# Will this change to a Trainium2 kernel pass its check?

The kernel runs 3 model parts in a row (ditl, mixerb, mamba370) on the 8 cores of one Trainium2 chip. It is written with Tile and Bass and kept as a source tree under src/, which a build step joins into one file. The check builds it, runs it in the instruction-level simulator with the race detector on, and compares the outputs with a reference. The source before the change passes.

## The change

~~~diff
--- a/src/common/mlp.py
+++ b/src/common/mlp.py
@@ -37,7 +37,7 @@
             src = out[:, 0 : len(tiles) * N].rearrange("p (f r t) -> p f r t", f=len(tiles), r=8)
             part, first = parts[tiles[0] // 4], tiles[0] % 4
             dst = part[:, :, first : first + len(tiles), :].rearrange("p r f t -> p f r t")
-            lane = (dve, act)[i % 2]
+            lane = (dve, act)[bank % 2]
             lane.after(ready)
             m_copy = lane.up(nc.vector.tensor_copy(dst, src) if lane is dve else nc.scalar.copy(dst, src))
             sec.free(m_copy, part)
--- a/src/ditl/ffn.py
+++ b/src/ditl/ffn.py
@@ -13,7 +13,7 @@
         _up(prog, sec, half)
 def down(prog, half, step):
     with prog.section(f"ffn_down_{half}{step}") as sec:
-        _down(prog, sec, half, None, DOWN[2 * step : 2 * step + 2])
+        _down(prog, sec, half, None, DOWN[step : step + 1])
 def _up(prog, sec, half):
     sb, h2, hid, root = prog.sb, prog.sb("h2_all_" + half), prog.sb("hid_" + half), prog.sb("root_all_" + half)
     idle.table(prog, "gelu")
--- a/src/ditl/loads.py
+++ b/src/ditl/loads.py
@@ -22,7 +22,7 @@
     parts = [(mod[:, i : i + 1024], w[:, 2048 + i : 3072 + i]) for i in range(0, 4096, 1024)]
     down = ins["ditl_w_down"]
     mats = [matrix(sb(n), ins["ditl_" + n][:, :], run=1024) for n in ("w_o", "w_up")]
-    return [(mod, parts)] + mats + [matrix(sb("w_dn_0"), down[0:256, :])], [matrix(sb("w_dn_1"), down[256:512, :], run=1024)]
+    return [(mod, parts)] + mats + [matrix(sb(f"w_dn_{i}"), down[256 * i : 256 * i + 256, :]) for i in range(2)]
 def sliced(prog):
     sb, ins, pid = prog.sb, prog.ins, prog.rank["pool"]
     own = [(sb("xo")[32 * i : 32 * i + 32, :], ins["ditl_x"][bass.ds(pid * 32 + 256 * i, 32), :]) for i in range(2)]
--- a/src/mamba370/config.py
+++ b/src/mamba370/config.py
@@ -11,6 +11,6 @@
 DT_BIAS, A_LOG, SKIP = 0, 4, 8
 ENTER_BANK, DT_BANK, TALL, RUN = 0, 2, 16, 32
 U_BANKS, GATE_BANK, DECAY_BANKS, CONV_BANKS = (3, 4, 3, 4), 7, (5, 6), (0, 1)
-LINK_BANK, TURN_BANK, MIX_BANKS = 6, 4, (7, 2)
-OUT, SS_BANK, SUM_BANKS = ((0, (0, 1)), (1, (2, 3)), (5, (4, 5)), (3, (6, 7))), 4, (2, 3)
+LINK_BANK, TURN_BANK, MIX_BANKS = 3, 4, (7, 2)
+OUT, SS_BANK, SUM_BANKS = ((0, (0, 1)), (1, (2, 3)), (6, (4, 5)), (5, (6, 7))), 4, (2, 3)
 
--- a/src/mamba370/plan.py
+++ b/src/mamba370/plan.py
@@ -11,8 +11,8 @@
             decay.mask(prog, h)
         idle.keep_warm(prog, sec, GATE_BANK, 5)
         proj.dt(prog, sec)
+        proj.gate(prog, 0)
         m_tall = norm.tall(prog, sec)
-        proj.gate(prog, 0)
         gates = proj.gate(prog, 1)
         softplus = decay.exponent(prog, sec, m_tall)
         m_dt, m_a = decay.dt(prog, softplus)
--- a/src/mixerb/fold.py
+++ b/src/mixerb/fold.py
@@ -13,7 +13,7 @@
                 inst = nc.tensor.matmul(shift[:, m : m + 1], w[:, ft, m * 128 : (m + 1) * 128], bias16[:, ft : ft + 1], start=ft == 0, stop=ft == FT - 1)
         dve.after(pe.up(inst))
         if block == 0:
-            idle.keep_warm(prog, sec, WARM_BANK, 3)
+            idle.keep_warm(prog, sec, WARM_BANK, 5)
         for ft in range(FT):
             gain = col[:, G_C[block] + ft : G_C[block] + ft + 1]
             m = dve.up(nc.vector.tensor_scalar(w[:, ft, :], w[:, ft, :], gain, None, ALU.mult))
--- a/src/schedule.py
+++ b/src/schedule.py
@@ -36,14 +36,16 @@
         fold.scale(prog, 0)
         fold.add_up(prog, 0)
         mixer.mix(prog, 0, sb("y0_all_b"))
+        ffn.down(prog, "a", 0)
         mixer_sums.begin(prog, 0, sb("y0_b")[:, 0:6, :])
+        gains.spread(prog, 1)
+        ffn.down(prog, "a", 1)
         mamba_setup.diagonals(prog)
-        gains.spread(prog, 1)
-        ffn.down(prog, "a", 0)
         mixer.add(prog, 0, "x2", sb("x2_own"))
         load_last(prog)
         fold.scale(prog, 1)
-        ffn.down(prog, "a", 1)
+        for step in (2, 3):
+            ffn.down(prog, "a", step)
         fold.add_up(prog, 1)
         exchange.let_pass("x2_all")
         exchange.scatter_parts("part_a")
@@ -64,7 +66,7 @@
         exchange.settle("sp", ["w_in", "w_om", "cd1", "cu1", "td1", "vec_b"])
         mamba.finish(prog)
 def load_ditl(prog):
-    prog.stream.run("loads_ditl", ditl_loads.rest(prog)[0], after=prog.sb("mod_all_a"))
+    prog.stream.run("loads_ditl", ditl_loads.rest(prog), after=prog.sb("mod_all_a"))
 def load_own(prog):
     vec = prog.sb("vec_b")
     prog.read_rank("pool")
@@ -73,7 +75,7 @@
 def load_down(prog):
     vec = prog.sb("vec_b")
     vectors = vector_rows(vec, mixerb_loads.vectors(prog.ins)) + mamba_loads.vectors(prog, vec)
-    loads = ditl_loads.rest(prog)[1] + [(vec, vectors)] + mixerb_loads.rows(prog) + mixerb_loads.block(prog, 0, run=1024)[0:3]
+    loads = [(vec, vectors)] + mixerb_loads.rows(prog) + mixerb_loads.block(prog, 0, run=1024)[0:3]
     prog.stream.run("loads_down", loads, after=prog.sb("h2_all_b"))
 def load_later(prog):
     loads = mixerb_loads.block(prog, 0)[3:] + mamba_loads.heads(prog) + mixerb_loads.block(prog, 1)[0:3]
~~~

## Review

The change moves the ffn_down sections, the w_dn loads, PSUM bank choices in mamba370 and the engine choice in src/common/mlp.py. The bank changes of mamba370 need the section order. This look at src/mamba370/plan.py asks which sections run in which order and what they wait on.

~~~text
$ cat -n src/mamba370/plan.py | sed -n '1,62p'
1	from src.common import idle
2	from src.mamba370 import conv, decay, mixing, norm, out, proj
3	from src.mamba370.config import DECAY_BANKS, GATE_BANK, GET, HEADS, PUT, VAL
4	def share_stats(prog):
5	    norm.stats(prog)
6	    prog.exchange.gather("rms", prog.sb("rms_mine"))
7	def run(prog):
8	    sb, act, dve = prog.sb, prog.act, prog.dve
9	    with prog.section("mamba") as sec:
10	        for h in (0, 1):
11	            decay.mask(prog, h)
12	        idle.keep_warm(prog, sec, GATE_BANK, 5)
13	        proj.dt(prog, sec)
14	        m_tall = norm.tall(prog, sec)
15	        proj.gate(prog, 0)
16	        gates = proj.gate(prog, 1)
17	        softplus = decay.exponent(prog, sec, m_tall)
18	        m_dt, m_a = decay.dt(prog, softplus)
19	        u = {GET: proj.u_tile(prog, GET)}
20	        m_neg = decay.runs(prog, sec, m_a)
21	        spread = [decay.spread(prog, sec, h) for h in (0, 1)]
22	        fades = [decay.fade(prog, 0, spread[0], m_neg), decay.fade(prog, 1, spread[1])]
23	        gu = proj.scale_gates(prog, gates)
24	        ub = {GET: proj.scale_u(prog, GET, u[GET])}
25	        u[PUT] = proj.u_tile(prog, PUT)
26	        ub[PUT] = proj.scale_u(prog, PUT, u[PUT])
27	        for h, tile in ((2, GET), (3, PUT)):
28	            decay.mask(prog, h, fades[h - 2])
29	            fades.append(decay.fade(prog, h, decay.spread(prog, sec, h)))
30	            both = conv.convolve(prog, tile, ub[tile])
31	        idle.table(prog, "silu")
32	        get_put = conv.silu(prog, GET, both)
33	        for tile in (VAL, VAL + 1):
34	            u[tile] = proj.u_tile(prog, tile, ub[tile - 2])
35	            ub[tile] = proj.scale_u(prog, tile, u[tile])
36	        linked = mixing.link(prog, get_put, fades[3])
37	        for tile in (VAL, VAL + 1):
38	            both = conv.convolve(prog, tile, ub[tile])
39	        m_sg = conv.silu_gates(prog, gu)
40	        values = conv.silu(prog, VAL, both)
41	        turned = mixing.turn_values(prog, values)
42	        mixing.skips(prog, gu, m_neg)
43	        idle.keep_warm(prog, sec, DECAY_BANKS[0], 2)
44	        lf = [mixing.weights(prog, h, linked, fades[h]) for h in range(HEADS)]
45	        m_vdt = mixing.values(prog, turned, m_dt)
46	        mixed = [mixing.heads(prog, i, lf[2 * i + 1], m_vdt) for i in range(2)]
47	        gated, squares = zip(*(mixing.gate(prog, i, mixed[i], m_sg) for i in range(2)))
48	        idle.keep_warm(prog, sec, DECAY_BANKS[0], 1)
49	        out.parts(prog, sec, gated, squares)
50	        idle.table(prog, "exp")
51	        work = [sb(n) for n in ("ub", "gu", "uc", "sg", "dt_pre", "dt_low", "dt", "a", "rate", "neg_run",
52	                                "fade", "lf", "vdt", "m2", "sqm", "diag", "ident", "rms_all")]
53	        for lane in prog.lanes:
54	            sec.hold(lane, *work)
55	        for lane in (act, dve):
56	            sec.hold(lane, *prog.banks.pairs)
57	    prog.exchange.scatter_parts("partu")
58	def finish(prog):
59	    out.finish(prog)
60	    for half in ("_0", "_1"):
61	        prog.exchange.gather("y2" + half, prog.sb("y2_row" + half))
62	    out.store(prog)
~~~

The printed lines show mamba as one hand-ordered section. This grep in docs asks where the rules of tile_critical and done are described.

~~~text
$ grep -rnE 'tile_critical|critical section|done=' docs
(library or docs, not printed)
~~~

The order in src/mamba370/plan.py puts proj.gate(0) after norm.tall at line 15; the change puts it before. This look at src/mamba370/proj.py asks which waits guard dt, gate and u banks.

~~~text
$ cat -n src/mamba370/proj.py | sed -n '1,33p'
1	from concourse import mybir
2	from src.common.elementwise import across
3	from src.mamba370.config import DT_BANK, GATE_BANK, HEADS, KT, T, U_BANKS, W_DT, W_GATE, W_U
4	from src.mamba370.norm import root
5	ALU = mybir.AluOpType
6	def dt(prog, sec):
7	    nc, sb, pe = prog.nc, prog.sb, prog.pe
8	    y, w, out = sb("y1_all"), sb("w_in"), prog.banks.f32(DT_BANK)
9	    for j in range(2):
10	        for q in range(4):
11	            for ft in range(KT):
12	                nc.tensor.matmul(out[32 * q : 32 * q + 32, j * HEADS : (j + 1) * HEADS], y[:, 4 * j + q, ft, :], w[:, ft, W_DT : W_DT + HEADS],
13	                                 start=ft == 0, stop=ft == KT - 1)
14	    sec.hold(pe, y, w)
15	def channels(prog, out, first):
16	    nc, pe, y, w = prog.nc, prog.pe, prog.sb("y1_all"), prog.sb("w_in")
17	    for ft in range(KT):
18	        inst = nc.tensor.matmul(out, w[:, ft, first : first + 128], y[:, :, ft, :], start=ft == 0, stop=ft == KT - 1)
19	    return pe.up(inst)
20	def u_tile(prog, tile, *free):
21	    prog.pe.after(*free)
22	    return channels(prog, prog.banks.f32(U_BANKS[tile])[:, 0:T], W_U[tile])
23	def gate(prog, i):
24	    return channels(prog, prog.banks.f32(GATE_BANK)[:, i * T : (i + 1) * T], W_GATE + 128 * i)
25	def scale_u(prog, tile, ready):
26	    nc, sb, dve = prog.nc, prog.sb, prog.dve
27	    dve.after(ready)
28	    return dve.up(nc.vector.tensor_tensor(sb("ub")[:, tile, 3 : 3 + T], prog.banks.f32(U_BANKS[tile])[:, 0:T], root(prog), ALU.mult))
29	def scale_gates(prog, ready):
30	    nc, sb, dve = prog.nc, prog.sb, prog.dve
31	    dve.after(ready)
32	    src = prog.banks.f32(GATE_BANK)[:, 0 : 2 * T].rearrange("p (i t) -> p i t", i=2)
33	    return dve.up(nc.vector.tensor_tensor(sb("gu")[:], src, across(root(prog), 2), ALU.mult))
~~~

The plan calls norm.tall between dt and gate. This look at src/mamba370/norm.py asks which bank tall writes and what waits it places on the engines, which gate(0) might have relied on.

~~~text
$ cat -n src/mamba370/norm.py | sed -n '1,20p'
1	from concourse import mybir
2	from src.common.own_norm import deviation, squares
3	from src.mamba370.config import A_LOG, DT_BANK, ENTER_BANK, EPS, HEADS, SOURCE, TALL
4	def stats(prog):
5	    nc, sb, y1 = prog.nc, prog.sb, prog.sb("y1")
6	    with prog.section("mamba_enter") as sec:
7	        m = squares(prog, sec, y1[:])
8	        sec.free(m, y1)
9	        deviation(prog, sec, sb("rms_mine"), SOURCE, EPS, ENTER_BANK, m)
10	        m = prog.act.up(nc.scalar.activation(sb("rate")[:], sb("heads")[:, A_LOG : A_LOG + HEADS], mybir.ActivationFunctionType.Exp))
11	        sec.free(m, sb("rate"), sb("heads"))
12	def root(prog):
13	    return prog.sb("rms_all")[:].rearrange("p r t -> p (r t)")
14	def tall(prog, sec):
15	    nc, sb, pe = prog.nc, prog.sb, prog.pe
16	    out = prog.banks.f32(DT_BANK)
17	    for j in range(2):
18	        inst = nc.tensor.matmul(out[:, TALL + j : TALL + j + 1], root(prog)[0:1, j * 128 : (j + 1) * 128], sb("one")[:], start=True, stop=True)
19	    sec.hold(pe, sb("rms_all"), sb("one"))
20	    return pe.up(inst)
~~~

LINK_BANK moves from 6 to 3, and bank 3 is also in U_BANKS. This look at src/mamba370/mixing.py asks what link waits on before it writes its bank and who reads it.

~~~text
$ cat -n src/mamba370/mixing.py | sed -n '1,51p'
1	from concourse import mybir
2	from src.common.elementwise import along
3	from src.mamba370.config import GET, HEADS, LINK_BANK, MIX_BANKS, PUT, T, TURN_BANK, VAL
4	ALU, ACTF = mybir.AluOpType, mybir.ActivationFunctionType
5	def link(prog, *ready):
6	    nc, sb, pe = prog.nc, prog.sb, prog.pe
7	    uc, out = sb("uc"), prog.banks.f32(LINK_BANK)
8	    pe.after(*ready)
9	    nc.tensor.matmul(out[:, 0:T], uc[:, PUT, 0:128], uc[:, GET, :], start=True, stop=True)
10	    return pe.up(nc.tensor.matmul(out[:, T : T + 128], uc[:, PUT, 128:256], uc[:, GET, 128:256], start=True, stop=True))
11	def turn_values(prog, *ready):
12	    nc, sb, pe = prog.nc, prog.sb, prog.pe
13	    uc, bank = sb("uc"), prog.banks.b16(TURN_BANK)
14	    pe.after(*ready)
15	    for j in range(2):
16	        for i in range(2):
17	            inst = nc.tensor.transpose(bank[:, j * 256 + i * 128 : j * 256 + (i + 1) * 128], uc[:, VAL + i, j * 128 : (j + 1) * 128], sb("ident")[:])
18	    return pe.up(inst)
19	def values(prog, *ready):
20	    nc, sb, dve = prog.nc, prog.sb, prog.dve
21	    dve.after(*ready)
22	    for j in range(2):
23	        src = prog.banks.b16(TURN_BANK)[:, j * 256 : (j + 1) * 256].rearrange("p (h e) -> p h e", h=HEADS)
24	        dst = sb("vdt")[:, j, :].rearrange("p (h e) -> p h e", h=HEADS)
25	        m = dve.up(nc.vector.tensor_tensor(dst, src, along(sb("dt")[:, j, :], 64), ALU.mult))
26	    return m
27	def weights(prog, head, *ready):
28	    nc, sb, dve = prog.nc, prog.sb, prog.dve
29	    dve.after(*ready)
30	    return dve.up(nc.vector.tensor_tensor(sb("lf")[:, head, :], sb("fade")[:, head, :], prog.banks.f32(LINK_BANK)[:, 0:384], ALU.mult))
31	def skips(prog, *free):
32	    nc, sb = prog.nc, prog.sb
33	    prog.pe.after(*free)
34	    for i in range(2):
35	        nc.tensor.matmul(prog.banks.f32(MIX_BANKS[i])[:, 0:T], sb("diag")[:, 16 + i, :], sb("uc")[:, VAL + i, :], start=True, stop=True)
36	def heads(prog, i, *ready):
37	    nc, sb, pe = prog.nc, prog.sb, prog.pe
38	    out, vdt, lf = prog.banks.f32(MIX_BANKS[i]), sb("vdt"), sb("lf")
39	    pe.after(*ready)
40	    for h in (2 * i, 2 * i + 1):
41	        rows = slice(64 * (h % 2), 64 * (h % 2) + 64)
42	        nc.tensor.matmul(out[rows, 0:T], vdt[:, 0, h * 64 : (h + 1) * 64], lf[:, h, 0:T], start=False, stop=False, skip_group_check=True)
43	        inst = nc.tensor.matmul(out[rows, 128:T], vdt[:, 1, h * 64 : (h + 1) * 64], lf[:, h, T:384], start=False, stop=True, skip_group_check=True)
44	    return pe.up(inst)
45	def gate(prog, i, *ready):
46	    nc, sb, act, dve = prog.nc, prog.sb, prog.act, prog.dve
47	    m2 = sb("m2")
48	    dve.after(*ready)
49	    m = dve.up(nc.vector.tensor_tensor(m2[:, i, :], prog.banks.f32(MIX_BANKS[i])[:, 0:T], sb("sg")[:, i, :], ALU.mult))
50	    act.after(m)
51	    return m, act.up(nc.scalar.activation(sb("sqm")[:, i, :], m2[:, i, :], ACTF.Square))
~~~

The OUT banks move to 0, 1, 6 and 5. This look at src/mamba370/out.py asks what the output groups wait on.

~~~text
$ cat -n src/mamba370/out.py | sed -n '1,54p'
1	from concourse import mybir
2	from src.common import idle
3	from src.common.elementwise import across
4	from src.common.mlp import add_up, down_parts, rows_of
5	from src.common.norms import inverse_root
6	from src.mamba370.config import EPS, FT, OUT, OWN, SS_BANK, SUM_BANKS, T
7	ALU = mybir.AluOpType
8	CHANNELS = 2048
9	ROW_BANKS = (0, 4)
10	def parts(prog, sec, gated, squares):
11	    nc, sb, pe, act = prog.nc, prog.sb, prog.pe, prog.act
12	    both, ss = prog.both("partu"), prog.banks.f32(SS_BANK)[:, 0:T]
13	    def sum_squares():
14	        pe.after(squares[-1])
15	        for i in range(2):
16	            inst = nc.tensor.matmul(ss, sb("ones")[:], sb("sqm")[:, i, :], start=i == 0, stop=i == 1)
17	        act.after(pe.up(inst))
18	        sec.free(act.up(nc.scalar.mul(both[0][:, :, 4, :], ss.rearrange("p (r t) -> p r t", r=8), 1.0 / CHANNELS)), both[0])
19	    down_parts(prog, sec, rows_of(sb("w_om")), sb("m2"), both, gated, OUT, midway=sum_squares)
20	    sec.hold(pe, sb("ones"), sb("w_om"))
21	def finish(prog):
22	    nc, sb, dve = prog.nc, prog.sb, prog.dve
23	    y1, rst, tmp = sb("y1"), sb("rst2"), sb("tmp2")
24	    half_of = FT // 2 * OWN
25	    banks = [prog.banks.f32(b) for b in SUM_BANKS]
26	    with prog.section("mamba_sum") as sec:
27	        idle.keep_warm(prog, sec, ROW_BANKS[1], 4)
28	        ready = [add_up(prog, sec, out[:, 0 : part.shape[2] * OWN], [part]) for out, part in zip(banks, prog.both("partu_all"))]
29	        ready[0] = inverse_root(prog, rst[:], banks[0][:, half_of : half_of + OWN], EPS, ready[0])
30	        for half in range(2):
31	            dve.after(ready[half])
32	            y2, tiles = sb(f"y2_{half}"), slice(4 * half, 4 * half + 4)
33	            dve.after(dve.up(nc.vector.tensor_tensor(tmp[:, tiles, :], banks[half][:, 0:half_of].rearrange("p (f t) -> p f t", f=4), across(rst[:], 4), ALU.mult)))
34	            for f, x in ((0, y1[:, 0:4, :]),) if half == 0 else ((4, y1[:, 4:6, :]), (6, y1[:, 0:2, :])):
35	                n_f = x.shape[1]
36	                m = dve.up(nc.vector.tensor_tensor(y2[:, f % 4 : f % 4 + n_f, :], tmp[:, f : f + n_f, :], x, ALU.add))
37	            turn(prog, sec, half, y2, m)
38	        sec.hold(prog.pe, sb("ident"))
39	        sec.hold(dve, y1, rst, tmp, prog.banks.pair(SUM_BANKS[0] // 2), prog.banks.pair(ROW_BANKS[1] // 2))
40	        sec.hold(prog.act, sb("eps"), rst, prog.banks.pair(SUM_BANKS[0] // 2), prog.banks.pair(ROW_BANKS[0] // 2))
41	def turn(prog, sec, half, y2, ready):
42	    nc, pe, out, rows = prog.nc, prog.pe, prog.banks.b16(ROW_BANKS[half])[0:OWN, 0:512], prog.sb(f"y2_row_{half}")
43	    pe.after(ready)
44	    for f in range(4):
45	        inst = nc.tensor.transpose(out[:, f * 128 : (f + 1) * 128], y2[:, f, :], prog.sb("ident")[:])
46	    m = pe.up(inst)
47	    sec.free(m, y2)
48	    lane = (prog.act, prog.dve)[half]
49	    lane.after(m)
50	    sec.free(lane.up(nc.vector.tensor_copy(rows[:], out) if half else nc.scalar.copy(rows[:], out)), rows)
51	def store(prog):
52	    for half, queue in enumerate((prog.nc.sync, prog.nc.scalar)):
53	        dst = prog.outs[2][:, half * 512 : (half + 1) * 512].rearrange("(r p) f -> p r f", p=OWN)
54	        queue.dma_start(out=dst, in_=prog.sb(f"y2_all_{half}")[:])
~~~

Banks 5 and 6 are DECAY_BANKS; plan.py lines 43 and 48 warm the first of them, bank 5. This look at src/mamba370/decay.py asks who writes and reads banks 5 and 6 and with which marks.

~~~text
$ cat -n src/mamba370/decay.py | sed -n '1,53p'
1	from concourse import mybir
2	from src.mamba370.config import DECAY_BANKS, DT_BANK, DT_BIAS, HEADS, RUN, TALL
3	ALU, ACTF = mybir.AluOpType, mybir.ActivationFunctionType
4	def exponent(prog, sec, ready):
5	    nc, sb, act, dve = prog.nc, prog.sb, prog.act, prog.dve
6	    pre, low, src, heads = sb("dt_pre"), sb("dt_low"), prog.banks.f32(DT_BANK), sb("heads")
7	    dve.after(ready)
8	    for j in range(2):
9	        m = dve.up(nc.vector.scalar_tensor_tensor(pre[:, j, :], src[:, j * HEADS : (j + 1) * HEADS], src[:, TALL + j : TALL + j + 1],
10	                                                  heads[:, DT_BIAS : DT_BIAS + HEADS], ALU.mult, ALU.add))
11	    dve.after(m)
12	    dve.after(dve.up(nc.vector.tensor_scalar(low[:], pre[:], -1.0, None, ALU.mult)))
13	    act.after(dve.up(nc.vector.tensor_tensor(low[:], low[:], pre[:], ALU.min)))
14	    act.after(act.up(nc.scalar.activation(low[:], low[:], ACTF.Exp)))
15	    sec.hold(dve, heads)
16	    return act.up(nc.scalar.activation(low[:], low[:], ACTF.Ln, bias=1.0))
17	def dt(prog, softplus):
18	    nc, sb, dve = prog.nc, prog.sb, prog.dve
19	    dts = sb("dt")
20	    dve.after(softplus)
21	    m_dt = dve.up(nc.vector.scalar_tensor_tensor(dts[:], sb("dt_pre")[:], 0.0, sb("dt_low")[:], ALU.max, ALU.add))
22	    dve.after(m_dt)
23	    return m_dt, dve.up(nc.vector.scalar_tensor_tensor(sb("a")[:], dts[:], -1.0, sb("rate")[:].unsqueeze(1).to_broadcast([128, 2, HEADS]), ALU.mult, ALU.mult))
24	def runs(prog, sec, ready):
25	    nc, sb, pe, dve = prog.nc, prog.sb, prog.pe, prog.dve
26	    out = prog.banks.f32(DT_BANK)[:, RUN : RUN + 2 * HEADS]
27	    pe.after(ready)
28	    m = pe.up(nc.tensor.matmul(out, sb("steps")[:, 0:128], sb("a")[:].rearrange("p j h -> p (j h)"), start=True, stop=True))
29	    sec.hold(pe, sb("a"), sb("steps"))
30	    dve.after(m)
31	    return dve.up(nc.vector.tensor_scalar(sb("neg_run")[:].rearrange("p j h -> p (j h)"), out, -1.0, None, ALU.mult))
32	def mask(prog, head, *bank_free):
33	    nc, sb = prog.nc, prog.sb
34	    prog.pe.after(*bank_free)
35	    out = prog.banks.f32(DECAY_BANKS[head % 2]).rearrange("p (b c) -> p b c", b=2)[:, :, 0:128]
36	    nc.tensor.matmul(out, sb("ident")[:], sb("mask")[:].unsqueeze(1).to_broadcast([128, 2, 128]), start=True, stop=False, skip_group_check=True)
37	def spread(prog, sec, head, *ready):
38	    nc, sb, pe = prog.nc, prog.sb, prog.pe
39	    a, step, out = sb("a"), sb("steps"), prog.banks.f32(DECAY_BANKS[head % 2])
40	    summand = lambda j: a[:, j, head : head + 1].to_broadcast([128, 128])
41	    pe.after(*ready)
42	    nc.tensor.matmul(out[:, 0:256], summand(0), step[:, 0:256], start=False, stop=False, skip_group_check=True)
43	    inst = nc.tensor.matmul(out[:, 128:384].rearrange("p (b t) -> p b t", b=2), summand(1), step[:, 0:128].unsqueeze(1).to_broadcast([128, 2, 128]),
44	                            start=False, stop=True, skip_group_check=True)
45	    sec.hold(pe, sb("mask"), sb("ident"))
46	    return pe.up(inst)
47	def fade(prog, head, *ready):
48	    nc, sb, act = prog.nc, prog.sb, prog.act
49	    src, out, neg = prog.banks.f32(DECAY_BANKS[head % 2]), sb("fade"), sb("neg_run")
50	    act.after(*ready)
51	    for j, cols in enumerate((slice(0, 256), slice(256, 384))):
52	        m = act.up(nc.scalar.activation(out[:, head, cols], src[:, cols], ACTF.Exp, bias=neg[:, j, head : head + 1]))
53	    return m
~~~

U_BANKS 3 and 4 are read by scale_u, whose mark goes to convolve. This look at src/mamba370/conv.py asks which engine reads what in the convolution and which marks return.

~~~text
$ cat -n src/mamba370/conv.py | sed -n '1,19p'
1	from concourse import mybir
2	from src.mamba370.config import CONV_BANKS, T
3	ACTF = mybir.ActivationFunctionType
4	def convolve(prog, tile, ready):
5	    nc, sb, pe = prog.nc, prog.sb, prog.pe
6	    out = prog.banks.f32(CONV_BANKS[tile // 2])[:, tile % 2 * T : (tile % 2 + 1) * T]
7	    pe.after(ready)
8	    for tap in range(4):
9	        inst = nc.tensor.matmul(out, sb("diag")[:, 4 * tile + tap, :], sb("ub")[:, tile, tap : tap + T], start=tap == 0, stop=tap == 3)
10	    return pe.up(inst)
11	def silu(prog, first, ready):
12	    nc, act = prog.nc, prog.act
13	    act.after(ready)
14	    dst = prog.sb("uc")[:, first : first + 2, :].rearrange("p i t -> p (i t)")
15	    return act.up(nc.scalar.activation(dst, prog.banks.f32(CONV_BANKS[first // 2]), ACTF.Silu))
16	def silu_gates(prog, ready):
17	    nc, sb, act = prog.nc, prog.sb, prog.act
18	    act.after(ready)
19	    return act.up(nc.scalar.activation(sb("sg")[:].rearrange("p i t -> p (i t)"), sb("gu")[:].rearrange("p i t -> p (i t)"), ACTF.Silu))
~~~

Link at mixing.py 7-10 writes its bank after get_put and fades[3]; scale_u(VAL) reads U_BANKS[VAL] by DVE with mark ub[VAL], for which the PE waits first at plan.py line 38, behind link. This look at src/mamba370/config.py asks whether VAL's bank is 3. The other hazards are the OUT banks and tall against gate.

~~~text
$ cat -n src/mamba370/config.py | sed -n '1,15p'
1	EPS = 1e-5
2	FT = 8
3	SOURCE = (0, 1, 2, 3, 4, 5, 0, 1)
4	KT = 6
5	T = 256
6	HEADS = 4
7	OWN = 32
8	GET, PUT, VAL = 0, 1, 2
9	W_U, W_GATE, W_DT = (128, 0, 256, 384), 512, 768
10	G_A, TAP_PG, TAP_VAL, G_O = 48, 56, 64, 72
11	DT_BIAS, A_LOG, SKIP = 0, 4, 8
12	ENTER_BANK, DT_BANK, TALL, RUN = 0, 2, 16, 32
13	U_BANKS, GATE_BANK, DECAY_BANKS, CONV_BANKS = (3, 4, 3, 4), 7, (5, 6), (0, 1)
14	LINK_BANK, TURN_BANK, MIX_BANKS = 6, 4, (7, 2)
15	OUT, SS_BANK, SUM_BANKS = ((0, (0, 1)), (1, (2, 3)), (5, (4, 5)), (3, (6, 7))), 4, (2, 3)
~~~

The docs grep pointed to the tile page, lines 118 to 160, for critical sections; this look asks whether Tile adds any wait inside a section body.

~~~text
$ cat -n docs/trainium-docs/programming-models/02-tile.md | sed -n '116,166p'
(library or docs, not printed)
~~~

Whether an unordered PSUM access is reported is open. This grep in docs asks where the race detector's rule is stated.

~~~text
$ grep -rnE '[Rr]ace detect|detect_race|race_detect|happens.before' docs
(library or docs, not printed)
~~~

Config lines 8 and 13 answer: VAL is 2 and its bank is 3. Tile adds no wait between instructions of a body, and each bank access is raw there. The grep pointed to memories/02-psum.md, lines 189 and 206; this look asks whether unordered accesses of two engines to one bank are reported.

~~~text
$ cat -n docs/trainium-docs/memories/02-psum.md | sed -n '180,215p'
(library or docs, not printed)
~~~

The psum page answers: unordered accesses of two engines to one bank and quadrant are reported, whatever their bytes. This check asks whether link on bank 3 races with the scale_u(VAL) read.

## Verdict

1. The change moves LINK_BANK from 6 to 3. In mamba370/config.py VAL is 2 and U_BANKS[2] is 3, so link shares a bank with u tile VAL.
2. DVE reads bank 3 in scale_u(VAL) (proj.py 28). Its mark ub[2] is first waited for by the PE in convolve at plan.py 38.
3. Link (plan.py 36, mixing.py 8-10) writes on the PE earlier, after get_put and fades[3], both ACT marks. get_put waits for the PE convolutions of GET and PUT, fades[3] for spread. u_tile(VAL+1) waits for ub[1]. None covers ub[2]. Before, bank 6 was last read by fade 3, which fades[3] guards.
4. A tile_critical body gets no internal waits from Tile, so PE write and DVE read are unordered: the hazard that weighs most, and it likely fires.
5. OUT banks 6 and 5: the PE has waited for fades[3], behind fades[2] on ACT. That hazard is closed.
6. Gate(0) before tall: same PE, banks 7 and 2; m_tall still follows dt. That hazard is closed.

Forecast: data race.

## The check

~~~text
tile_stack_ditl_mixerb_mamba370.py: 49 modules, 1925 lines
E   concourse.bass_interp.WorkerRaceCondition: Worker process crashed during simulation: 1 (exit code 1), 2 (exit code 1), 3 (exit code 1), 4 (exit code 1), 5 (exit code 1), 6 (exit code 1), 7 (exit code 1), 8 (exit code 1)
E   Worker 1 raised bass_rust.PsumBankConflict: PSUM bank conflict (core 0): PE WRITE(pair1) and the earlier DVE READ(pair1) both use PSUM bank 3, partitions 0-31, and nothing orders them: the earlier instruction is DVE instruction #192 and engine PE is only synchronized with DVE instructions through #191. Two engines may not access one 2048-byte PSUM bank within the same 32-partition quadrant at the same time, reads included and whether or not their bytes overlap (here partitions 0-127 on DVE and 0-127 on PE): the bank is one single-ported RAM per partition and the hardware does not arbitrate. On trn2 the NEFF runs to completion and NRT reports TRAINIUM_NC_ERROR_TYPE_PSUM_COLLISION (NRT_EXEC_COMPLETED_WITH_ERR, code 1004), a colliding read can return corrupted data and a colliding Activation or DVE write is mostly dropped; measured for every pairing of a PE write, an Activation read or write and a DVE read or write in one block, clean across quadrants and across banks. Order the two with a semaphore wait, or put them on different banks. (neuron-cc's scheduler fences such pairs, in a
E   Prior Instruction I-2599 : DVE TensorTensor wait:S[lane_pe]>=145 out=[dt.bfloat16@timed_kernel/ub_183_set+523:[[1040, 128], [1, 256]]] in=[dt.float32@pair1_set+512:[[1024, 128], [1, 256]], dt.float32@timed_kernel/rms_all_250_set:[[256, 128], [1, 256]]] op=AluOpType.mult  update:S[lane_dve]++1 layer=timed_kernel
E   Current Instruction I-2611 :  PE Matmult wait:S[lane_act]>=108 out=[dt.float32@pair1_set+512:[[1024, 128], [1, 256]]] in=[dt.bfloat16@timed_kernel/uc_216_set:[[1024, 128], [1, 256]], dt.bfloat16@timed_kernel/uc_216_set+256:[[1024, 128], [1, 128]]] start_tensor_calc=True stop_tensor_calc=True tile_size=(128, 128) tile_position=(0, 0)  layer=timed_kernel
E   Prior READ AP: PhysicalAccessPattern(ap=[[1024, 128], [1, 256]], offset=512, dtype=dt.float32, dynamic_ap_info=None, memref='pair1', memsetref='pair1_set', shape_register=None, bass_ap=None)
E   Current WRITE AP: PhysicalAccessPattern(ap=[[1024, 128], [1, 256]], offset=512, dtype=dt.float32, dynamic_ap_info=None, memref='pair1', memsetref='pair1_set', shape_register=None, bass_ap=None)
E   Prior Instruction Traceback:
E     File "test_sim_stack_ditl_mixerb_mamba370.py", line 1161, in test_tile_stack_ditl_mixerb_mamba370
E       _rtest()
E     File "test_sim_stack_ditl_mixerb_mamba370.py", line 867, in test_tile_stack_ditl_mixerb_mamba370
E       _ret = tile_stack_ditl_mixerb_mamba370_kernel(tc, ins, outs)
E     File "src/main.py:8, in tile_stack_ditl_mixerb_mamba370_kernel
E       schedule__run(tc, ins, outs)
E     File "src/schedule.py:63, in schedule__run
E       mamba370_plan__run(prog)
E     File "src/mamba370/plan.py:35, in mamba370_plan__run
E       ub[tile] = mamba370_proj__scale_u(prog, tile, u[tile])
E     File "src/mamba370/proj.py:28, in mamba370_proj__scale_u
E       return dve.up(nc.vector.tensor_tensor(sb("ub")[:, tile, 3 : 3 + mamba370_config__T], prog.banks.f32(mamba370_config__U_BANKS[tile])[:, 0:mamba370_config__T], mamba370_norm__root(prog), mamba370_proj__ALU.mult))
E   Current Instruction Traceback:
E     File "test_sim_stack_ditl_mixerb_mamba370.py", line 1161, in test_tile_stack_ditl_mixerb_mamba370
E       _rtest()
E     File "test_sim_stack_ditl_mixerb_mamba370.py", line 867, in test_tile_stack_ditl_mixerb_mamba370
E       _ret = tile_stack_ditl_mixerb_mamba370_kernel(tc, ins, outs)
E     File "src/main.py:8, in tile_stack_ditl_mixerb_mamba370_kernel
E       schedule__run(tc, ins, outs)
E     File "src/schedule.py:63, in schedule__run
E       mamba370_plan__run(prog)
E     File "src/mamba370/plan.py:36, in mamba370_plan__run
E       linked = mamba370_mixing__link(prog, get_put, fades[3])
E     File "src/mamba370/mixing.py:9, in mamba370_mixing__link
E       nc.tensor.matmul(out[:, 0:mamba370_config__T], uc[:, mamba370_config__PUT, 0:128], uc[:, mamba370_config__GET, :], start=True, stop=True)
E   (The other workers' errors are in this exception's `raised`, and on stderr.)
1 failed
~~~

## Finding the cause

The run answered yes: PE matmul at mixing.py 9 and DVE read at proj.py 28 conflict on bank 3, with PE synchronized only through DVE instruction 191. This patch asks whether link passes once the PE also waits for the mark ub[VAL].

The message names PsumBankConflict on pair1, bank 3: DVE instruction 192, the tensor_tensor of scale_u (proj.py 28, plan.py 35), reads the bank, and the matmul of link (mixing.py 9, plan.py 36) writes it, while PE is synchronized with DVE through 191. The change set LINK_BANK from 6 to 3, and U_BANKS[VAL] is 3. Link waits for get_put and fades[3], both ACT marks; neither implies ub[VAL], and u_tile(VAL+1) waits for the older ub[1]. The PE first waits for ub[VAL] in convolve at plan.py 38, behind link. The mark fades[3] stays, and the warm matmuls on bank 5 and the output groups on banks 6 and 5 come after the fades that read those banks.

~~~diff
--- a/src/mamba370/plan.py
+++ b/src/mamba370/plan.py
@@ -33,7 +33,7 @@
         for tile in (VAL, VAL + 1):
             u[tile] = proj.u_tile(prog, tile, ub[tile - 2])
             ub[tile] = proj.scale_u(prog, tile, u[tile])
-        linked = mixing.link(prog, get_put, fades[3])
+        linked = mixing.link(prog, get_put, fades[3], ub[VAL])
         for tile in (VAL, VAL + 1):
             both = conv.convolve(prog, tile, ub[tile])
         m_sg = conv.silu_gates(prog, gu)
~~~

The PE waits for the DVE read of bank 3 before link writes it, so the reported conflict likely disappears. No cycle arises, since scale_u(VAL) needs PE work issued earlier. The kernel likely passes with matching outputs.

~~~text
tile_stack_ditl_mixerb_mamba370.py: 49 modules, 1925 lines
Relative error of output 0 in the simulator: 2.399e-03
Relative error of output 1 in the simulator: 4.899e-03
Relative error of output 2 in the simulator: 6.423e-03
1 passed
~~~

## Why

The change set LINK_BANK in src/mamba370/config.py from 6 to 3, the bank that U_BANKS gives to tile VAL. In src/mamba370/plan.py the DVE reads it in scale_u (line 35) and the PE writes it in link (line 36). Link waited for get_put and fades[3], both ACT marks. The run reported PsumBankConflict on bank 3: the read was DVE instruction 192, and PE was synchronized with DVE only through 191. With ub[VAL] added to link's waits and the rest of the change kept, the kernel passed. Here link failed on bank 3 without a wait for that bank's last DVE read; it held on bank 3 with the wait for ub[VAL] and, in the source before the change, on bank 6, whose last read before link is marked by fades[3].

Read before the verdict: src/mamba370/plan.py:1-62, src/mamba370/proj.py:1-33, src/mamba370/norm.py:1-20, src/mamba370/mixing.py:1-51, src/mamba370/out.py:1-54, src/mamba370/decay.py:1-53, src/mamba370/conv.py:1-19, src/mamba370/config.py:1-15, docs/trainium-docs/programming-models/02-tile.md:116-166, docs/trainium-docs/memories/02-psum.md:180-215.
